# Will this change to a Trainium2 kernel pass its check?

The kernel runs 3 model parts in a row (fastc, vitl, phimoe) on the 8 cores of one Trainium2 chip. It is written with Tile and Bass and kept as a source tree under src/, which a build step joins into one file. The check builds it, runs it in the instruction-level simulator with the race detector on, and compares the outputs with a reference. The source before the change passes.

## The change

~~~diff
--- a/src/common/exchange.py
+++ b/src/common/exchange.py
@@ -14,20 +14,31 @@
     def gather(self, m, *moves):
         sems = [next(self.sems) for _ in moves]
         for arm in m.tc.SwitchCoreId([mybir.EngineType.Pool], n=128):
-            chip, rank = arm.logical // 8 * 8, arm.logical % 8
-            peers = [get_cc_xor_peer_info(chip + r, r) for r in range(1, 8)]
+            rank = arm.logical % 8
             if not rank:
                 self.cc.wait_entry_barrier(synchronizes=[out for out, _ in moves])
             for sem, (out, src) in zip(sems, moves):
                 if rank:
-                    to = peers[rank - 1]
-                    self.cc.remote_dma(out[:, rank, :], src, remote_sem=sem, pid=to.peer_pid, routing_id=to.peer_routing_id, dma_engine_mask=to.peer_dma_mask)
+                    self.cc.remote_dma(out[:, rank, :], src, remote_sem=sem, **route(arm, 0))
                 else:
-                    self.cc.wait_inc(sem, sum(p.peer_dma_mask.bit_count() for p in peers), acquire=[out])
+                    inc = sum(route(arm, r)["dma_engine_mask"].bit_count() for r in range(1, 8))
+                    self.cc.wait_inc(sem, inc, acquire=[out])
+    def from_core(self, m, rank, out, src):
+        sem = next(self.sems)
+        for arm in m.tc.SwitchCoreId([mybir.EngineType.Pool], n=128):
+            if arm.logical % 8 == rank:
+                for r in (0, 1, 2, 3, 4, 5, 6, 7):
+                    self.cc.remote_dma(out, src, remote_sem=sem, **route(arm, r))
+            else:
+                self.cc.wait_entry_barrier(synchronizes=[out])
+            self.cc.wait_inc(sem, route(arm, rank)["dma_engine_mask"].bit_count(), acquire=[out])
 @contextmanager
 def opened(m, outs, sends, stream=None):
     with m.tc.collective(replica_groups=EVERYONE, shared_outs=outs, sems=sends, stream=stream) as cc:
         yield Opened(cc)
+def route(arm, rank):
+    to = get_cc_xor_peer_info(arm.logical, arm.logical % 8 ^ rank)
+    return dict(pid=to.peer_pid, routing_id=to.peer_routing_id, dma_engine_mask=to.peer_dma_mask)
 def on_core_0(m, engine):
     for arm in m.tc.SwitchCoreId([engine], n=128):
         if arm.logical % 8 == 0:
--- a/src/phimoe/state.py
+++ b/src/phimoe/state.py
@@ -15,7 +15,7 @@
         self.flag = at("ph_flag", [128, 1], F32)
         self.avg = at("ph_avg", [128, 128], BF16)
         self.last_send = at("ph_last_send", [128, 8, ROWS], BF16)
-        self.last_got = at("ph_last_got", [128, 8, 8 * ROWS], BF16)
+        self.last_got = at("ph_last_got", [128, 8, ROWS], BF16)
         self.last_hid = at("ph_last_hid", [128, 4, ROWS], BF16)
         self.last_x = at("ph_last_x", [128, 8 * ROWS], F32)
         self.share = at("ph_share", [128, 8 * ROWS], BF16)
--- a/src/schedule.py
+++ b/src/schedule.py
@@ -31,15 +31,15 @@
     with opened(m, [f.V[:, :, 0:64]], 3, "values") as cc:
         values(m, f)
         cc.send(*values_to_heads(f))
-    stream.start(4, 5, 6, behind=(f.kT, f.V))
+    stream.start(4, 5, 6, 7, behind=(f.kT, f.V))
     with opened(m, [f.mix_got[0:84, :, :]], 1) as cc:
         fc_attend.attend(m, f)
         cc.send(fc_attend.to_owners(f))
     load_small(m, f, v, h)
-    stream.start(7, 8, 9, behind=(f.mix_got,))
+    stream.start(8, 9, behind=(f.mix_got,))
     with opened(m, [c[:, :, :, :] for c in v.c_all], 2) as cc:
         conv(m, f)
-        stream.start(10, 11)
+        stream.start(10)
         ffn(m, f, f.x, "f2", f.f2up, f.f2down, Fold(m, v), then_out(m, f), 5, now=(0,))
         turn_out(m, f, 0)
         cc.send(to_next(f, v, 0))
@@ -50,9 +50,9 @@
 def vitl(m, f, v, h, stream, y0_all):
     turn_bias(m, v)
     enter(m, v)
-    stream.start(12, 13, behind=v.c_all)
+    stream.start(11, 12, behind=v.c_all)
     aside(m, (), *to_rows(f, y0_all))
-    stream.start(14)
+    stream.start(13, 14)
     v.load_late(m, y0_all)
     with opened(m, [v.mix_got[:, :, :]], 1) as cc:
         vl_attend.attend(m, v)
@@ -63,7 +63,7 @@
     own = Own(m, v)
     with opened(m, [h.last_got[:, :, :]], 1) as cc:
         project(m, v, h)
-        cc.send(last_to_all(h))
+        last_to_all(m, h, cc)
     with opened(m, [h.shares[:, :, :]], 1) as cc:
         last_mlp(m, v, h, own)
         cc.send(shares_to_all(h))
--- a/src/vitl/last.py
+++ b/src/vitl/last.py
@@ -4,14 +4,13 @@
 from src.vitl.config import SLOPE
 def last_mlp(m, v, h, own):
     nc, pe, act, dve, rows = m.nc, m.pe, m.act, m.dve, slice(LAST, LAST + ROWS)
-    got = h.last_got[:, 7, :].rearrange("p (k t) -> p k t", t=ROWS)
     with section(m, "vl_last") as done:
         own.begin(done)
         own.up(8)
         ps = [m.arena.bank(6)[:, ROWS * j : ROWS * j + ROWS] for j in range(4)]
         for j in range(4):
             for k in range(8):
-                last = nc.tensor.matmul(ps[j], lhsT=v.up[0][:, k, 128 * j : 128 * j + 128], rhs=got[:, k, :], start=k == 0, stop=k == 7)
+                last = nc.tensor.matmul(ps[j], lhsT=v.up[0][:, k, 128 * j : 128 * j + 128], rhs=h.last_got[:, k, :], start=k == 0, stop=k == 7)
         act.wait(pe.did(last))
         for j in range(4):
             hid = act.did(nc.scalar.activation(out=h.last_hid[:, j, :], in_=ps[j], func=ACT.Silu, scale=SLOPE, bias=v.b_up[:, j : j + 1]))
--- a/src/vitl/project.py
+++ b/src/vitl/project.py
@@ -1,6 +1,5 @@
 from src.common.consts import add_row
 from src.common.engines import section
-from src.common.exchange import to_all
 from src.common.names import ALU
 from src.common.norms import Turner, in_turn
 from src.common.warm import keep_warm
@@ -47,6 +46,6 @@
         done.act = [v.mixT, v.cols.cols]
         done.dve = [v.mixT, v.cols.cols, v.xb, v.b_down, *s.own(), *s.xn, m.arena.pairs[2]]
         done.pool = [s.rstd, s.mv, m.const.half]
-def last_to_all(h):
-    return to_all(h.last_got[:, :, :], h.last_send[:, :, :].rearrange("p k t -> p (k t)"), "R p f -> S p R f")
+def last_to_all(m, h, cc):
+    cc.from_core(m, 7, h.last_got[:, :, :], h.last_send[:, :, :])
 
~~~

## Review

Nothing has been printed yet beyond the change itself. This read of src/common/exchange.py is to show how the collective is opened, how send and gather place their semaphores, and what happens on entry and exit barriers in the source before the change.

~~~text
$ cat -n src/common/exchange.py | sed -n '1,80p'
1	from contextlib import contextmanager
2	from concourse import mybir
3	from concourse.replica_groups import get_cc_xor_peer_info
4	from src.common.engines import whole
5	from src.common.names import EVERYONE
6	class Opened:
7	    def __init__(self, cc):
8	        self.cc, self.sems = cc, iter(cc.sems)
9	    def send(self, *moves):
10	        for out, src, kind, pattern, sizes in moves:
11	            sem = next(self.sems)
12	            inc = self.cc.remote_dma_broadcast_einops(out, src, remote_sem=sem, sizes=sizes, exact_deps=True, **{kind: pattern})
13	            self.cc.wait_inc(sem, inc, acquire=[out])
14	    def gather(self, m, *moves):
15	        sems = [next(self.sems) for _ in moves]
16	        for arm in m.tc.SwitchCoreId([mybir.EngineType.Pool], n=128):
17	            chip, rank = arm.logical // 8 * 8, arm.logical % 8
18	            peers = [get_cc_xor_peer_info(chip + r, r) for r in range(1, 8)]
19	            if not rank:
20	                self.cc.wait_entry_barrier(synchronizes=[out for out, _ in moves])
21	            for sem, (out, src) in zip(sems, moves):
22	                if rank:
23	                    to = peers[rank - 1]
24	                    self.cc.remote_dma(out[:, rank, :], src, remote_sem=sem, pid=to.peer_pid, routing_id=to.peer_routing_id, dma_engine_mask=to.peer_dma_mask)
25	                else:
26	                    self.cc.wait_inc(sem, sum(p.peer_dma_mask.bit_count() for p in peers), acquire=[out])
27	@contextmanager
28	def opened(m, outs, sends, stream=None):
29	    with m.tc.collective(replica_groups=EVERYONE, shared_outs=outs, sems=sends, stream=stream) as cc:
30	        yield Opened(cc)
31	def on_core_0(m, engine):
32	    for arm in m.tc.SwitchCoreId([engine], n=128):
33	        if arm.logical % 8 == 0:
34	            yield
35	def aside(m, behind, *moves):
36	    with opened(m, [out for out, *_ in moves], len(moves), "aside") as cc:
37	        if behind:
38	            m.nc.gpsimd.keepalive_nop([m.nc.gpsimd.lower_ap(whole(t)) for t in behind])
39	        cc.send(*moves)
40	def in_written_order(m):
41	    return m.tc.manual_schedule(engines={mybir.EngineType.Pool, mybir.EngineType.SP})
42	def to_all(out, src, pattern, **sizes):
43	    return out, src, "repeat", pattern, sizes or None
44	def swap(out, src, pattern, **sizes):
45	    return out, src, "rearrange", pattern, sizes or None
~~~

The read shows that gather waits on the entry barrier in the rank 0 arm and sends from the others, with the wait counted from popcounts of the DMA masks. This search is to show where wait_entry_barrier, remote_dma, wait_inc and get_cc_xor_peer_info are defined in the library.

~~~text
$ grep -rnE 'def (wait_entry_barrier|remote_dma\w*|wait_inc|get_cc_xor_peer_info|collective|keepalive_nop|SwitchCoreId|_?ensure\w*barrier\w*)|class \w*Collective' lib/concourse
(library or docs, not printed)
~~~

This read of lib/concourse/tile.py, lines 1108 to 1187, is to show what remote_dma requires and whether it waits for the entry barrier itself.

~~~text
$ cat -n lib/concourse/tile.py | sed -n '1108,1187p'
(library or docs, not printed)
~~~

A remote_dma call takes the entry-barrier wait along with it if no earlier operation of that collective stands in the same basic block. This read of src/schedule.py is to show the whole order of collectives and stream.start calls, so that the changes of the weight stream can be placed against the tiles they follow.

~~~text
$ cat -n src/schedule.py | sed -n '1,80p'
1	from src.common.exchange import aside, in_written_order, on_core_0, opened
2	from src.common.names import BF16, SP
3	from src.common.stream import Stream
4	from src.fastc import attend as fc_attend
5	from src.fastc.conv import conv
6	from src.fastc.config import EPS
7	from src.fastc.ffn import ffn, then_norm
8	from src.fastc.final import second_group, then_out, to_next, to_rows, turn_out
9	from src.fastc.qkv import queries_keys, to_heads, values, values_to_heads
10	from src.fastc.start import Meanwhile, load_small, start
11	from src.fastc.state import Fastc
12	from src.phimoe import attend as ph_attend
13	from src.phimoe.leave import leave, mix_to_all, y2_of_all
14	from src.phimoe.prepare import prepare
15	from src.phimoe.rows import shares_to_all
16	from src.phimoe.state import Phimoe
17	from src.vitl import attend as vl_attend
18	from src.vitl.config import PIECES
19	from src.vitl.enter import enter
20	from src.vitl.fold import Fold, fold_bias_now
21	from src.vitl.last import last_mlp
22	from src.vitl.mlp import Own, rest
23	from src.vitl.project import last_to_all, project, turn_bias
24	from src.vitl.state import Vitl
25	def fastc(m, f, v, h, stream):
26	    start(m, f, stream)
27	    ffn(m, f, f.xin, "f1", f.f1up, f.f1down, Meanwhile(m, f), then_norm(m, f, EPS), 3)
28	    with opened(m, [f.qT[0:64, :], f.kT[0:64, :]], 2) as cc:
29	        queries_keys(m, f)
30	        cc.send(*to_heads(f))
31	    with opened(m, [f.V[:, :, 0:64]], 3, "values") as cc:
32	        values(m, f)
33	        cc.send(*values_to_heads(f))
34	    stream.start(4, 5, 6, behind=(f.kT, f.V))
35	    with opened(m, [f.mix_got[0:84, :, :]], 1) as cc:
36	        fc_attend.attend(m, f)
37	        cc.send(fc_attend.to_owners(f))
38	    load_small(m, f, v, h)
39	    stream.start(7, 8, 9, behind=(f.mix_got,))
40	    with opened(m, [c[:, :, :, :] for c in v.c_all], 2) as cc:
41	        conv(m, f)
42	        stream.start(10, 11)
43	        ffn(m, f, f.x, "f2", f.f2up, f.f2down, Fold(m, v), then_out(m, f), 5, now=(0,))
44	        turn_out(m, f, 0)
45	        cc.send(to_next(f, v, 0))
46	        second_group(m, f)
47	        fold_bias_now(m, v)
48	        turn_out(m, f, 1)
49	        cc.send(to_next(f, v, 1))
50	def vitl(m, f, v, h, stream, y0_all):
51	    turn_bias(m, v)
52	    enter(m, v)
53	    stream.start(12, 13, behind=v.c_all)
54	    aside(m, (), *to_rows(f, y0_all))
55	    stream.start(14)
56	    v.load_late(m, y0_all)
57	    with opened(m, [v.mix_got[:, :, :]], 1) as cc:
58	        vl_attend.attend(m, v)
59	        cc.send(vl_attend.to_owners(v))
60	    m.nc.sync.dma_start(out=m.outs[0][:, :], in_=y0_all[:, :])
61	    prepare(m, h)
62	    stream.start(16, behind=(v.mix_got,))
63	    own = Own(m, v)
64	    with opened(m, [h.last_got[:, :, :]], 1) as cc:
65	        project(m, v, h)
66	        cc.send(last_to_all(h))
67	    with opened(m, [h.shares[:, :, :]], 1) as cc:
68	        last_mlp(m, v, h, own)
69	        cc.send(shares_to_all(h))
70	    stream.start(17, 15, 18, behind=(h.shares,))
71	    return own
72	def phimoe(m, v, h, own):
73	    store = m.nc.sync.dma_start
74	    rows = m.outs[1][:, :].rearrange("(r p) f -> p r f", p=128)
75	    def y1_out(i):
76	        cols = slice(PIECES[i][0], PIECES[i][0] + PIECES[i][1])
77	        store(out=rows[:, 0, cols], in_=v.y1[i][:, :])
78	        store(out=rows[:, 1:8, cols], in_=h.y1_all[i][:, 1:8, :])
79	    with opened(m, [h.mix_all[:, :, :]], 1) as cc:
80	        ph_attend.attend(m, h, own)
~~~

This search is to list which weights stand in which stream slot.

~~~text
$ grep -rnE '\.(add|add_at|place|load|emit)\(|(arena|m\.arena)\.on\(|self\.loads|slot' src
src/vitl/state.py:34:        self.raw, self.folded = (stream.place(n, 6, b, k, 384) for n, b, k in (("vl_raw", 0, 8), ("vl_folded", 6144, 4)))
src/vitl/state.py:35:        self.low = m.arena.on("vl_low", [128, 384], F32, RING_AT + 6 * SLOT + 9216)
src/vitl/state.py:36:        stream.load("vl_raw", 6, self.raw, [(self.raw[:, :, 128 * j : 128 * j + 128], i["vitl_w_" + k].rearrange("(k p) n -> p k n", p=128))
src/vitl/state.py:38:        self.wo = stream.add("vl_wo", 7, 0, i["vitl_w_o"])
src/vitl/state.py:40:        self.up, self.down = ([stream.place(f"vl_{n}{j}", s + j, 0, 8, 1024) for j in range(4)] for n, s in (("up", 8), ("down", 12)))
src/vitl/state.py:43:            stream.load(f"vl_up{j}", 8 + j, self.up[j], [(self.up[j][:, :, 512 * a : 512 * a + 512], up[:, :, m.ds(first[a] * 512, 512)]) for a in range(2)])
src/vitl/state.py:44:            stream.load(f"vl_down{j}", 12 + j, self.down[j], [(self.down[j][:, 4 * a : 4 * a + 4, :], down[:, m.ds(first[a] * 4, 4), :]) for a in range(2)])
src/vitl/state.py:48:        self.cols.load(m, done, m.nc.sync)
src/common/stream.py:9:        self.m, self.loads = m, {}
src/common/stream.py:10:    def add(self, name, slot, inner, src):
src/common/stream.py:11:        t = self.place(name, slot, inner, src.shape[0] // 128, src.shape[1])
src/common/stream.py:12:        self.load(name, slot, t, [(t[:, :, :], src.rearrange("(k p) n -> p k n", p=128))])
src/common/stream.py:14:    def place(self, name, slot, inner, k, n):
src/common/stream.py:15:        return self.m.arena.on(name, [128, k, n], BF16, RING_AT + (slot % RING) * SLOT + inner)
src/common/stream.py:16:    def add_at(self, name, slot, offset, src):
src/common/stream.py:17:        t = self.m.arena.at(name, [128, src.shape[0] // 128, src.shape[1]], BF16) if offset is None else self.m.arena.on(name, [128, src.shape[0] // 128, src.shape[1]], BF16, offset)
src/common/stream.py:18:        self.load(name, slot, t, [(t[:, :, :], src.rearrange("(k p) n -> p k n", p=128))])
src/common/stream.py:20:    def load(self, name, slot, tensor, moves):
src/common/stream.py:21:        self.loads.setdefault(slot, []).append((name, tensor, moves))
src/common/stream.py:22:    def start(self, *slots, behind=()):
src/common/stream.py:25:            self.emit(done, *slots)
src/common/stream.py:27:    def emit(self, done, *slots):
src/common/stream.py:28:        for s in slots:
src/common/stream.py:29:            for name, tensor, moves in self.loads.pop(s):
src/phimoe/state.py:14:        self.keys, self.values = (m.arena.on("ph_" + n, [128, OWN, 2, 128], BF16, FIXED_AT + b) for n, b in (("keys", 0), ("values", 8192)))
src/phimoe/state.py:23:        self.y1_all = [m.arena.on(f"ph_y1_all{i}", [128, 8, width], BF16, RING_AT + 2 * SLOT + 16 * first)
src/phimoe/state.py:51:        self.wq = stream.add_at("ph_wq", 16, None, i["phimoe_w_q"])
src/phimoe/state.py:52:        self.wk, self.wv, self.wo = (stream.add_at("ph_w" + c, s, RING_AT + b, i["phimoe_w_" + c]) for c, s, b in (("k", 17, 0), ("v", 17, 4096), ("o", 18, 8192)))
src/phimoe/state.py:64:        self.cols.load(m, done, q, [(self.cols.rows[r + j : r + j + 1, c : c + 64], i[k]) for j, k in enumerate(("phimoe_cos", "phimoe_sin")) for c in (0, 64)])
src/build.py:29:            out.add(n.name)
src/build.py:36:                out.add(n.id)
src/build.py:38:                out.add(n.name)
src/build.py:90:            top and self.strong.add(home)
src/build.py:96:                top and self.strong.add(home)
src/build.py:176:        seen.add(a)
src/build.py:182:        begun.add(name)
src/fastc/start.py:13:    f.early.load(m, done, nc.scalar)
src/fastc/start.py:14:    f.taps.load(m, done, nc.scalar)
src/fastc/start.py:21:    stream.emit(done, 0, 1)
src/fastc/start.py:25:    f.late.load(m, done, q, [(f.late.rows[r : r + 8, 64 * c : 64 * c + 64], i["fastc_b_" + k].rearrange("(h e) -> h e", e=64)) for c, k in enumerate("qk")])
(44 lines in all)
~~~

The slots are named: vl_wo stands in slot 7, vl_up0 to vl_up3 in slots 8 to 11, vl_down0 to vl_down3 in slots 12 to 15. Ring slots share bytes modulo RING by src/common/stream.py line 15. This search is to show how the entry barrier of a collective is built.

~~~text
$ grep -rnE 'neighbo|_entry_barrier_wait_once|_BarrierPath|barrier_group_sizes|hears|heard' lib/concourse/tile.py
(library or docs, not printed)
~~~

Still to be weighed are the barrier's reach and the ring bytes of slots 7, 11 and 13. This read of the rest of src/schedule.py is to show where gather stands, and what runs after the last collective.

~~~text
$ cat -n src/schedule.py | sed -n '72,130p'
72	def phimoe(m, v, h, own):
73	    store = m.nc.sync.dma_start
74	    rows = m.outs[1][:, :].rearrange("(r p) f -> p r f", p=128)
75	    def y1_out(i):
76	        cols = slice(PIECES[i][0], PIECES[i][0] + PIECES[i][1])
77	        store(out=rows[:, 0, cols], in_=v.y1[i][:, :])
78	        store(out=rows[:, 1:8, cols], in_=h.y1_all[i][:, 1:8, :])
79	    with opened(m, [h.mix_all[:, :, :]], 1) as cc:
80	        ph_attend.attend(m, h, own)
81	        cc.send(mix_to_all(h))
82	    y1 = [(h.y1_all[i][:, :, :], v.y1[i][:, :]) for i in range(3)]
83	    with opened(m, [y1[0][0]], 1, "aside") as cc:
84	        rest(m, v, own, 32 - own.k)
85	        cc.gather(m, y1[0])
86	    with opened(m, [h.y2_all[:, :], y1[1][0], y1[2][0]], 3) as cc:
87	        leave(m, h, own)
88	        rest(m, v, own, 32)
89	        cc.gather(m, (y2_of_all(h), h.y2[:, :]), y1[1], y1[2])
90	    for _ in on_core_0(m, SP):
91	        y1_out(0)
92	        store(out=m.outs[2][:, 0:256], in_=h.y2[:, :])
93	        store(out=m.outs[2][:, 256:2048], in_=h.y2_all[:, 256:2048])
94	        y1_out(1)
95	        y1_out(2)
96	def run(m):
97	    y0_all = m.nc.dram_tensor("y0_all", [1280, 512], BF16)
98	    stream = Stream(m)
99	    f, v, h = Fastc(m, stream), Vitl(m, stream), Phimoe(m, stream)
100	    m.arena.check()
101	    with in_written_order(m):
102	        fastc(m, f, v, h, stream)
103	        phimoe(m, v, h, vitl(m, f, v, h, stream, y0_all))
~~~

src/schedule.py shows that both gathers stand last on their stream, while last_got is followed by shares on the same unnamed stream; a further hazard is that core s no longer sends after its own barrier wait. The search pointed to lib/concourse/tile.py 2266: how are barrier counts protected there?

~~~text
$ cat -n lib/concourse/tile.py | sed -n '2266,2345p'
(library or docs, not printed)
~~~

The lines from 2266 are being read for the barrier rule. This read of lib/concourse/tile.py from 2346 is to show how many semaphores and steps the barrier has, and whether successive collectives share the semaphores with one count.

~~~text
$ cat -n lib/concourse/tile.py | sed -n '2346,2425p'
(library or docs, not printed)
~~~

The lines from 2363 ask for alternate_barrier_sems where transfers do not tie every core to every other, and opened in src/common/exchange.py line 29 does not pass it. This read of lib/concourse/tile.py from 126 is to show how many steps a barrier of 8 cores has on trn2.

~~~text
$ cat -n lib/concourse/tile.py | sed -n '126,150p'
(library or docs, not printed)
~~~

Lines 145 to 146 of lib/concourse/tile.py give one barrier step for 8 cores. This read of lib/concourse/tile.py from 2425 is to show what the next collective's ready signal waits for, and whether anything keeps it behind another core's barrier wait.

~~~text
$ cat -n lib/concourse/tile.py | sed -n '2425,2504p'
(library or docs, not printed)
~~~

Lines 2482 to 2491 of lib/concourse/tile.py pass wait_slots to the barrier's first signal as wait_collective_sems. The slots 11 and 13 are started later than before, so a reader of vl_up3 or vl_down1 ahead of the start would be a bad read. This read of src/vitl/mlp.py is to show where Own first reads v.up and v.down.

~~~text
$ cat -n src/vitl/mlp.py | sed -n '1,60p'
1	from src.common.engines import Banks, section
2	from src.common.names import ACT, ALU
3	from src.common.norms import in_turn
4	from src.vitl.config import PIECES, SLOPE
5	class Own:
6	    def __init__(self, m, v):
7	        self.m, self.v, self.t, self.piece, self.k = m, v, 0, 0, 0
8	    def begin(self, done):
9	        self.done, self.banks, self.made, self.used = done, Banks(self.m, (0, 1, 2, 3)), {}, {}
10	    def end(self):
11	        for tick, tensor in self.used.values():
12	            self.done.at(tick, tensor)
13	    def use(self, tick, *tensors):
14	        for t in tensors:
15	            self.used[tick[0], id(t)] = tick, t
16	    def up(self, n):
17	        m, v, nc = self.m, self.v, self.m.nc
18	        for t in range(self.t, self.t + n):
19	            b, w = self.banks.take(), v.up[t // 8]
20	            ps = m.arena.bank(b)[:, 0:128]
21	            for i, k in enumerate(in_turn(8)):
22	                last = nc.tensor.matmul(ps, lhsT=w[:, k, t % 8 * 128 : t % 8 * 128 + 128], rhs=v.hT[:, k, :], start=i == 0, stop=i == 7)
23	            ready = m.pe.did(last)
24	            m.act.wait(ready)
25	            self.made[t] = m.act.did(nc.scalar.activation(out=v.hid[t // 8][:, t % 8, :], in_=ps, func=ACT.Silu, scale=SLOPE, bias=v.b_up[:, t : t + 1]))
26	            self.banks.give(b, self.made[t])
27	            self.use(ready, w, v.hT, m.arena.pairs[b // 2])
28	            self.use(self.made[t], v.hid[t // 8], v.b_up, m.arena.pairs[b // 2])
29	        self.t += n
30	    def down(self, n):
31	        m, v, nc = self.m, self.v, self.m.nc
32	        for i in range(n):
33	            (first, width, b), k = PIECES[self.piece], self.k
34	            ps, pair = m.arena.bank(b)[:, 0:width], m.arena.pairs[b // 2]
35	            m.pe.wait(self.made.get(k), None if k else self.banks.free.get(b))
36	            last = nc.tensor.matmul(ps, lhsT=v.hid[k // 8][:, k % 8, :], rhs=v.down[k // 8][:, k % 8, first : first + width], start=k == 0, stop=k == 31)
37	            self.k = (k + 1) % 32
38	            if k % 8 == 7 or i == n - 1:
39	                ready = m.pe.did(last)
40	                self.use(ready, v.hid[k // 8], v.down[k // 8], pair)
41	            if k == 31:
42	                m.dve.wait(ready)
43	                y1 = v.y1[self.piece]
44	                made = m.dve.did(nc.vector.scalar_tensor_tensor(y1[:, :], ps, 1 / SLOPE, v.xb[:, first : first + width], ALU.mult, ALU.add))
45	                self.use(made, y1, v.xb, pair)
46	                self.piece += 1
47	def rest(m, v, own, n):
48	    with section(m, "vl_rest") as done:
49	        own.begin(done)
50	        own.down(n)
51	        own.end()
~~~

The one hazard that the lines make fire is the reused barrier count after a body where cores other than 7 send nothing.

## Verdict

1. The change replaces the broadcast of last_send by eight remote_dma sends from core 7, shrinks last_got, and moves stream slots 7, 11 and 13.
2. Before, each core sent to every core after its own entry-barrier wait, so the arrivals a core's next ready signal waits for proved that all cores had passed that barrier.
3. Now cores 0 to 6 wait for the barrier and send nothing. Core r hears from core 7 alone, and may issue the ready signal of the shares collective (src/schedule.py line 67, same unnamed stream) while core s still waits at the last_got barrier.
4. The barrier is one step of 8 on one shared semaphore (tile.py 145 to 146, 2480 to 2491). Lines 2363 to 2367 require alternate_barrier_sems for such bodies; opened in exchange.py line 29 does not pass it. The early signal of r can stand in for a missing one at s: a semaphore race. Both gathers stand last on their streams, so they escape this.
5. In stream, vl_wo is the tenant of slot 7, free before; vl_up3 and vl_down1 start before Own is made and their readers in mlp.py.

Forecast: semaphore race.

## The check

~~~text
tile_stack_fastc_vitl_phimoe.py: 39 modules, 1861 lines
E   concourse.bass_interp.WorkerRaceCondition: Worker process crashed during simulation: 1 (exit code 1), 2 (exit code 1), 3 (exit code 1), 4 (exit code 1), 5 (exit code 1), 6 (exit code 1), 7 (exit code 1)
E   Worker 1 raised bass_rust.SemaphoreRace: Pool (I-3037) waits for semaphore $255 monotonic_255 >= 80, which can be met by core 1 (I-2930) (incremented it to 66), core 5 (I-2930) (incremented it to 68), core 7 (I-2930) (incremented it to 70), core 2 (I-2930) (incremented it to 72), core 0 (I-2930) (incremented it to 74), core 4 (I-2930) (incremented it to 76), core 6 (I-2930) (incremented it to 78), core 3 (I-2930) (incremented it to 80) and also by core 2 (I-2930) (incremented it to 72), core 0 (I-2930) (incremented it to 74), core 4 (I-2930) (incremented it to 76), core 6 (I-2930) (incremented it to 78), core 3 (I-2930) (incremented it to 80), core 7 (I-3390) (incremented it to 82), core 1 (I-3390) (incremented it to 84), core 2 (I-3390) (incremented it to 86): on hardware the wait may pass after either.
E   (The other workers' errors are in this exception's `raised`, and on stderr.)
1 failed
~~~

## Finding the cause

The run reports it so: a SemaphoreRace where the last_got wait for 80 can be met by signals of I-3390. This search is to show in check.log which source lines I-2930, I-3037 and I-3390 stand on, and how the other workers' errors read.

~~~text
$ grep -rnE 'I-2930|I-3037|I-3390|SemaphoreRace|exchange\.py|schedule\.py|semaphores|ran out|exhaust' check.log
29:bass_rust.SemaphoreRace: Pool (I-3033) waits for semaphore $255 monotonic_255 >= 80, which can be met by core 1 (I-2930) (incremented it to 66), core 5 (I-2930) (incremented it to 68), core 7 (I-2930) (incremented it to 70), core 2 (I-2930) (incremented it to 72), core 0 (I-2930) (incremented it to 74), core 4 (I-29
43:bass_rust.SemaphoreRace: Pool (I-3037) waits for semaphore $255 monotonic_255 >= 80, which can be met by core 1 (I-2930) (incremented it to 66), core 5 (I-2930) (incremented it to 68), core 7 (I-2930) (incremented it to 70), core 2 (I-2930) (incremented it to 72), core 0 (I-2930) (incremented it to 74), core 4 (I-29
57:bass_rust.SemaphoreRace: Pool (I-3035) waits for semaphore $255 monotonic_255 >= 80, which can be met by core 5 (I-2930) (incremented it to 66), core 1 (I-2930) (incremented it to 68), core 7 (I-2930) (incremented it to 70), core 2 (I-2930) (incremented it to 72), core 0 (I-2930) (incremented it to 74), core 4 (I-29
71:bass_rust.SemaphoreRace: Pool (I-3022) waits for semaphore $255 monotonic_255 >= 80, which can be met by core 1 (I-2930) (incremented it to 66), core 5 (I-2930) (incremented it to 68), core 7 (I-2930) (incremented it to 70), core 2 (I-2930) (incremented it to 72), core 0 (I-2930) (incremented it to 74), core 4 (I-29
87:bass_rust.SemaphoreRace: core 7 (I-3390) increments semaphore 255:monotonic_255 from 80 to 82 and is ordered neither after Pool (I-3043)'s wait for it >= 80 nor after core 1 (I-2930) (incremented it to 66), core 5 (I-2930) (incremented it to 68), core 7 (I-2930) (incremented it to 70), core 2 (I-2930) (incremented i
103:bass_rust.SemaphoreRace: core 7 (I-3390) increments semaphore 255:monotonic_255 from 82 to 84 and is ordered neither after Pool (I-3041)'s wait for it >= 80 nor after core 2 (I-2930) (incremented it to 66), core 1 (I-2930) (incremented it to 68), core 5 (I-2930) (incremented it to 70), core 7 (I-2930) (incremented 
119:bass_rust.SemaphoreRace: core 7 (I-3390) increments semaphore 255:monotonic_255 from 82 to 84 and is ordered neither after Pool (I-3039)'s wait for it >= 80 nor after core 1 (I-2930) (incremented it to 66), core 5 (I-2930) (incremented it to 68), core 7 (I-2930) (incremented it to 70), core 2 (I-2930) (incremented 
134:E   Worker 1 raised bass_rust.SemaphoreRace: Pool (I-3037) waits for semaphore $255 monotonic_255 >= 80, which can be met by core 1 (I-2930) (incremented it to 66), core 5 (I-2930) (incremented it to 68), core 7 (I-2930) (incremented it to 70), core 2 (I-2930) (incremented it to 72), core 0 (I-2930) (incremented it
~~~

The instructions of the message are being searched in check.log. This search over lib/concourse is to show how the stream and the alternation enter the barrier key and the issue-order token, to choose between the two cures.

~~~text
$ grep -rnE 'def (_barrier_keys|_collective_token|collective_wait_slots|take_collective_slots|collective_fits)|alternate_barrier_sems|_get_or_alloc_barrier' lib/concourse
(library or docs, not printed)
~~~

The key and token are being located. This search over src is to show every collective that is opened and its stream, so that the count of 80 can be checked and an unused stream name can be chosen.

~~~text
$ grep -rnE 'opened\(|aside\(|tc\.collective|cc\.send|from_core|cc\.gather|"values"|stream=' src
src/vitl/project.py:50:    cc.from_core(m, 7, h.last_got[:, :, :], h.last_send[:, :, :])
src/schedule.py:28:    with opened(m, [f.qT[0:64, :], f.kT[0:64, :]], 2) as cc:
src/schedule.py:30:        cc.send(*to_heads(f))
src/schedule.py:31:    with opened(m, [f.V[:, :, 0:64]], 3, "values") as cc:
src/schedule.py:33:        cc.send(*values_to_heads(f))
src/schedule.py:35:    with opened(m, [f.mix_got[0:84, :, :]], 1) as cc:
src/schedule.py:37:        cc.send(fc_attend.to_owners(f))
src/schedule.py:40:    with opened(m, [c[:, :, :, :] for c in v.c_all], 2) as cc:
src/schedule.py:45:        cc.send(to_next(f, v, 0))
src/schedule.py:49:        cc.send(to_next(f, v, 1))
src/schedule.py:54:    aside(m, (), *to_rows(f, y0_all))
src/schedule.py:57:    with opened(m, [v.mix_got[:, :, :]], 1) as cc:
src/schedule.py:59:        cc.send(vl_attend.to_owners(v))
src/schedule.py:64:    with opened(m, [h.last_got[:, :, :]], 1) as cc:
src/schedule.py:67:    with opened(m, [h.shares[:, :, :]], 1) as cc:
src/schedule.py:69:        cc.send(shares_to_all(h))
src/schedule.py:79:    with opened(m, [h.mix_all[:, :, :]], 1) as cc:
src/schedule.py:81:        cc.send(mix_to_all(h))
src/schedule.py:83:    with opened(m, [y1[0][0]], 1, "aside") as cc:
src/schedule.py:85:        cc.gather(m, y1[0])
src/schedule.py:86:    with opened(m, [h.y2_all[:, :], y1[1][0], y1[2][0]], 3) as cc:
src/schedule.py:89:        cc.gather(m, (y2_of_all(h), h.y2[:, :]), y1[1], y1[2])
src/common/exchange.py:26:    def from_core(self, m, rank, out, src):
src/common/exchange.py:36:def opened(m, outs, sends, stream=None):
src/common/exchange.py:37:    with m.tc.collective(replica_groups=EVERYONE, shared_outs=outs, sems=sends, stream=stream) as cc:
src/common/exchange.py:46:def aside(m, behind, *moves):
src/common/exchange.py:47:    with opened(m, [out for out, *_ in moves], len(moves), "aside") as cc:
src/common/exchange.py:50:        cc.send(*moves)
src/phimoe/state.py:14:        self.keys, self.values = (m.arena.on("ph_" + n, [128, OWN, 2, 128], BF16, FIXED_AT + b) for n, b in (("keys", 0), ("values", 8192)))
src/fastc/qkv.py:51:    with section(m, "values") as done:
~~~

src/schedule.py shows five collectives without a stream up to last_got at lines 28, 35, 40, 57 and 64, and check.log names I-3390 as the unordered increment. The search pointed to lib/concourse/tile.py 1978: what token does a newly named stream take?

~~~text
$ cat -n lib/concourse/tile.py | sed -n '1978,2026p'
(library or docs, not printed)
~~~

The token of a stream is being read. This read of lib/concourse/tile_slot_turns.py, which the first search pointed to at line 141, is to show which slots a ready signal waits for when two streams interleave.

~~~text
$ cat -n lib/concourse/tile_slot_turns.py | sed -n '135,195p'
(library or docs, not printed)
~~~

The slots of a ready signal are being read. This read of check.log is to show the whole text of one worker's error, with the later increments it names.

~~~text
$ cat -n check.log | sed -n '76,92p'
87	bass_rust.SemaphoreRace: core 7 (I-3390) increments semaphore 255:monotonic_255 from 80 to 82 and is ordered neither after Pool (I-3043)'s wait for it >= 80 nor after core 1 (I-2930) (incremented it to 66), core 5 (I-2930) (incremented it to 68), core 7 (I-2930) (incremented it to 70), core 2 (I-2930) (incremented it to 72), core 0 (I-2930) (incremented it to 74), core 4 (I-2930) (incremented it to 76), core 6 (I-2930) (incremented it to 78), core 3 (I-2930) (incremented it to 80), which that wait counted: on hardware it may land first and be what that wait saw instead.
88	Worker 3 failed:
~~~

Lines 1986 to 1988 of lib/concourse/tile.py take the name of the first barrier semaphore as the token where no stream is named, and check.log line 87 names the unordered increment of core 7. Does a barrier set of its own for the last_got body, with no later signal on it, remove the ambiguous count?

The message names the entry-barrier semaphore 255. Five unnamed-stream collectives up to last_got (src/schedule.py lines 28, 35, 40, 57, 64) bring it to 80: each of 8 signals adds 2, and I-2930 takes it from 64 to 80. I-3390, likely the ready signal of shares at line 67, raises it further. Before, each core sent after its barrier wait, so a full set of arrivals ordered that signal behind all waits. from_core lets core 7 alone send, so a core with its data signals shares while another may still wait for 80, and that signal may replace a missing one. The line that set it off is the last_to_all call at line 66, while line 64 kept the shared barrier semaphore that shares reuses.

~~~diff
--- a/src/schedule.py
+++ b/src/schedule.py
@@ -61,7 +61,7 @@
     prepare(m, h)
     stream.start(16, behind=(v.mix_got,))
     own = Own(m, v)
-    with opened(m, [h.last_got[:, :, :]], 1) as cc:
+    with opened(m, [h.last_got[:, :, :]], 1, "last") as cc:
         project(m, v, h)
         last_to_all(m, h, cc)
     with opened(m, [h.shares[:, :, :]], 1) as cc:
~~~

The kernel likely passes: the stream named last has a barrier semaphore that one collective uses once, so no later signal can meet its wait, and the shares signal then follows the all-to-all arrivals of the vitl mix_got collective. The arrival count of the single sender likely holds.

~~~text
tile_stack_fastc_vitl_phimoe.py: 39 modules, 1861 lines
Relative error of output 0 in the simulator: 3.694e-03
Relative error of output 1 in the simulator: 4.542e-03
Relative error of output 2 in the simulator: 5.673e-03
1 passed
~~~

## Why

The change puts from_core, where core 7 alone sends, in place of the broadcast of last_send from every core. Core 7's arrivals do not show that the other cores have passed the last_got barrier. The changed run raised SemaphoreRace on semaphore 255: Pool's wait for 80 could be met by eight I-2930 increments, or by five of them plus three I-3390 increments, likely ready signals of shares. Naming the last_got stream "last" in src/schedule.py was the sole edit before the passing run; from_core stayed. No run separates the barrier count of its own from other effects of the new stream. With last_got and shares both on the unnamed stream, the broadcast from every core held and core 7's sends alone failed, while those sends held with last_got on a stream of its own.

Read before the verdict: src/common/exchange.py:1-80, lib/concourse/tile.py:1108-1187, src/schedule.py:1-80, src/schedule.py:72-130, lib/concourse/tile.py:2266-2345, lib/concourse/tile.py:2346-2425, lib/concourse/tile.py:126-150, lib/concourse/tile.py:2425-2504, src/vitl/mlp.py:1-60.
